# Will this change to a Trainium2 kernel pass its check?

The kernel runs 3 model parts in a row (bertl, mixerl, mpt1b) on the 8 cores of one Trainium2 chip. It is written with Tile and Bass and kept as a source tree under src/, which a build step joins into one file. The check builds it, runs it in the instruction-level simulator with the race detector on, and compares the outputs with a reference. The source before the change passes.

## The change

~~~diff
--- a/src/bertl/attention.py
+++ b/src/bertl/attention.py
@@ -1,14 +1,11 @@
 from src.bertl import inproj, probs, scores
 from src.common.order import run, weave
 from src.common.section import Section
-def _qkv(k, b):
-    yield from inproj.queries_keys(k, b)
-    yield from inproj.values(k, b)
 def _uses(k, s, names, pairs):
     names = names + [n for n in sorted(k.used, key=str) if isinstance(n, str)]
     pairs = sorted({*pairs, *(n for n in k.used if not isinstance(n, str))})
     k.used.clear()
-    for line in (s.pe, s.act, s.dve):
+    for line in (s.pe, s.act, s.dve, s.pool):
         if line.n:
             s.ends(line.last(), *(k.a[n] for n in names), *(k.a.pairs[i] for i in pairs))
 def columns_early(k):
@@ -18,24 +15,32 @@
     k.free[7] = s.dve.mark(nc.vector.tensor_copy(out=a["cols0"][:], in_=out))
     s.act.wait(k.free[7])
 def head(k, b):
-    names = [f"x{j}" for j in range(5 * b, 5 * b + 5)] + [f"xT{b}", "ident", "wq", "wk", "wv", "cols0", "q", "kk", "v", "bv"]
+    names = [f"x{j}" for j in range(5 * b, 5 * b + 5)] + [f"xT{b}", "ident", "wq", "wk", "wv", "cols0", "v", "bv"]
     with Section(k, f"head{b}") as s:
         if b == 0:
-            for j in range(5):
+            for j in range(3):
                 inproj.flip_tile(k, j)
             columns_early(k)
-            run(_qkv(k, 0))
+            run(inproj.queries_keys(k, 0, 0))
+            for j in range(3, 5):
+                inproj.flip_tile(k, j)
+            run(inproj.queries_keys(k, 0, 320))
+            scores.split(k, 0)
+            run(inproj.values(k, 0))
         else:
             other = scores.both(k, 0, ((0, 4), (4, 1)))
             for j in range(5, 10):
                 inproj.flip_tile(k, j, dve=False)
                 run(other, 1)
-            weave(inproj.queries_keys(k, 1), other, 2)
+            weave(inproj.queries_keys(k, 1, 0), other, 2)
+            weave(inproj.queries_keys(k, 1, 320), other, 2)
+            scores.split(k, 1)
             weave(inproj.values(k, 1), other, 1)
             run(other)
-            names += ["part", "row"]
-        _uses(k, s, names + (["nm"] if b else ["vecs0"]), range(4))
-NAMES = ["q", "kk", "v", "row", "ones"]
+            names += ["part"]
+        _uses(k, s, names + QK + (["nm"] if b else ["vecs0"]), range(4))
+QK = ["q0", "q1", "kk", "k0", "k1"]
+STEP = ["q0", "q1", "k0", "k1", "v"]
 NORM = ["ls", "rec"]
 def block0(k):
     with Section(k, "block0") as s:
@@ -43,15 +48,15 @@
         weave(probs.mixed(k, 0, 0, 3, k.a["mixA"], 0), other)
         weave(probs.mixed(k, 0, 3, 2, k.a["mixA"], 3), other)
         run(other)
-        _uses(k, s, NAMES + NORM + ["nm", "part", "ident", "mixA"], [2, 3])
+        _uses(k, s, STEP + NORM + ["kk", "nm", "part", "ident", "mixA"], [2, 3])
 def tile5(k):
     with Section(k, "tile5") as s:
         run(probs.mixed(k, 1, 0, 1, k.a["mixA"], 5))
-        _uses(k, s, NAMES + NORM + ["mixA"], [2])
+        _uses(k, s, STEP + NORM + ["mixA"], [2])
 def group_b(k, steps):
     if k.mix_b is None:
         k.mix_b = probs.mixed(k, 1, 1, 4, k.a["mixB"], 0)
     with Section(k, "group_b") as s:
         run(k.mix_b, steps)
-        _uses(k, s, NAMES + ([] if steps else NORM + ["mixB"]), [2])
+        _uses(k, s, STEP + ([] if steps else NORM + ["mixB"]), [2])
 
--- a/src/bertl/inproj.py
+++ b/src/bertl/inproj.py
@@ -24,20 +24,19 @@
 def turn(k):
     k.turns += 1
     return 4 + k.turns % 2
-def queries_keys(k, b):
+def queries_keys(k, b, c0):
     nc, a, s = k.nc, k.a, k.s
-    for c0, tiles in ((0, 3), (320, 5)):
-        for w, bias, out in (("wq", "b_q", "q"), ("wk", "b_k", "kk")):
-            i = turn(k)
-            bank = a.bank(i)[:, :320]
-            s.pe.wait(k.free[i], *(m for j in range(tiles) for m in k.xt_ready[5 * b + j]))
-            for n in range(8):
-                mm = nc.tensor.matmul(bank, lhsT=a[w][:, n, :], rhs=a[f"xT{b}"][:, n, c0 : c0 + 320], start=n == 0, stop=n == 7)
-            s.act.wait(s.pe.mark(mm))
-            col = a["cols0"][:, COL[bias] : COL[bias] + 1]
-            k.free[i] = s.act.mark(nc.scalar.activation(out=a[out][:, b * 640 + c0 : b * 640 + c0 + 320], in_=bank, func=ACT.Identity, bias=col))
-            k.qk_ready[b] = k.free[i]
-            yield
+    for w, bias, out in (("wq", "b_q", "q0"), ("wk", "b_k", "kk")):
+        i = turn(k)
+        bank = a.bank(i)[:, :320]
+        s.pe.wait(k.free[i], *(m for j in range(5 if c0 else 3) for m in k.xt_ready[5 * b + j]))
+        for n in range(8):
+            mm = nc.tensor.matmul(bank, lhsT=a[w][:, n, :], rhs=a[f"xT{b}"][:, n, c0 : c0 + 320], start=n == 0, stop=n == 7)
+        s.act.wait(s.pe.mark(mm))
+        col = a["cols0"][:, COL[bias] : COL[bias] + 1]
+        k.free[i] = s.act.mark(nc.scalar.activation(out=a[out][:, b * 640 + c0 : b * 640 + c0 + 320], in_=bank, func=ACT.Identity, bias=col))
+        k.qk_ready[b] = k.free[i]
+        yield
 def values(k, b):
     nc, a, s = k.nc, k.a, k.s
     for t0, n in ((0, 4), (4, 1)):
@@ -51,9 +50,10 @@
             if t < n - 1:
                 yield
         s.dve.wait(s.pe.mark(mm))
-        bias = a["bv"][:].unsqueeze(1).broadcast_to([128, n, 128])
-        src = bank[:, : n * 128].rearrange("p (t e) -> p t e", t=n)
-        k.free[i] = s.dve.mark(nc.vector.tensor_tensor(out=a["v"][:, 5 * b + t0 : 5 * b + t0 + n, :], in0=src, in1=bias, op=ALU.add))
+        src = bank[:, : n * 128].rearrange("p (t h e) -> p t h e", t=n, h=2)
+        bias = a["bv"][:].rearrange("p (h e) -> p h e", h=2).unsqueeze(1).broadcast_to([128, n, 2, 64])
+        dst = a["v"][:, 5 * b + t0 : 5 * b + t0 + n, :].rearrange("p t (x e) -> p t x e", x=4)[:, :, 0:4:3, :]
+        k.free[i] = s.dve.mark(nc.vector.tensor_tensor(out=dst, in0=src, in1=bias, op=ALU.add))
         k.v_ready[b] = k.free[i]
         yield
 
--- a/src/bertl/plan.py
+++ b/src/bertl/plan.py
@@ -24,19 +24,15 @@
     "wq": (150016, (128, 8, 128), BF, 0, 0),
     "wk": (152064, (128, 8, 128), BF, 0, 0),
     "wv": (154112, (128, 8, 128), BF, 0, 0),
-    "q": (156160, (128, 1280), BF, 0, 1),
-    "kk": (158720, (128, 1280), BF, 0, 1),
-    "v": (161280, (128, 10, 128), BF, 0, 1),
-    "nm": (163840, (128, 10, 128), BF, 0, 1),
-    "row": (166400, (128, 1280), BF, 0, 1),
-    "p0": (168960, (128, 2, 512), BF, 0, 1),
-    "p1": (171008, (128, 2, 512), BF, 0, 1),
-    "p2": (173056, (128, 2, 512), BF, 0, 1),
-    "p3": (150016, (128, 2, 512), BF, 1, 1),
-    "ls": (175104, (128, 512), F32, 0, 1),
-    "rec": (177152, (128, 512), F32, 0, 1),
-    "mixA": (179200, (128, 8, 96), BF, 0, 1),
-    "mixB": (180736, (128, 8, 64), BF, 0, 1),
+    "q0": (156160, (128, 1280), BF, 0, 1),
+    "q1": (158720, (128, 1280), BF, 0, 1),
+    "kk": (161280, (128, 1280), BF, 0, 1),
+    "k0": (163840, (128, 1280), BF, 0, 1),
+    "k1": (166400, (128, 1280), BF, 0, 1),
+    "v": (168960, (128, 10, 256), BF, 0, 1),
+    "nm": (174080, (128, 10, 128), BF, 0, 1),
+    "mixA": (176640, (128, 8, 96), BF, 0, 1),
+    "mixB": (178176, (128, 8, 64), BF, 0, 1),
     "xbA": (183808, (96, 1024), F32, 0, 1),
     "xbB": (187904, (64, 1024), F32, 0, 1),
     "xoA": (192000, (96, 1024), BF, 0, 0),
@@ -51,6 +47,10 @@
 }
 for _i, _n in enumerate(("bo", "ga", "ba", "gm", "bm", "bd")):
     PLAN["r_" + _n] = (67584 + 2048 * _i, (96, 1024), BF, 0, 4 if _n in ("gm", "bm") else 2)
+for _i in range(4):
+    PLAN[f"p{_i}"] = (109056 + 2048 * _i, (128, 2, 512), BF, 1, 1)
+PLAN["ls"] = (117248, (128, 512), F32, 1, 1)
+PLAN["rec"] = (119296, (128, 512), F32, 1, 1)
 for _j in range(10):
     PLAN[f"x{_j}"] = (109056 + 2048 * _j, (128, 1024), BF, 0, 0)
 for _j in range(6):
--- a/src/bertl/probs.py
+++ b/src/bertl/probs.py
@@ -4,7 +4,6 @@
     nc, a = k.nc, k.a
     w = n * 128
     cols = slice((5 * b + t0) * 128, (5 * b + t0 + n) * 128)
-    av, su = a.bank(4)[:, :w], a.bank(5)[:, :w]
     steps = []
     for r in range(5 + LAG):
         s = k.s
@@ -14,11 +13,7 @@
             keys = slice((5 * b + r) * 128, (5 * b + r + 1) * 128)
             s.pe.wait(k.free[2 * i], k.row_ready[b])
             for h in range(2):
-                hp = slice(64 * h, 64 * h + 64)
-                nc.tensor.matmul(pair[:, h, :w], lhsT=a["kk"][hp, keys], rhs=a["q"][hp, cols], start=True, stop=False)
-            for h in range(2):
-                one = slice(64 * h, 64 * h + 1)
-                mm = nc.tensor.matmul(pair[:, h, :w], lhsT=a["ones"][one, :], rhs=a["row"][one, cols], start=False, stop=True)
+                mm = nc.tensor.matmul(pair[:, h, :w], lhsT=a[f"k{h}"][:, keys], rhs=a[f"q{h}"][:, cols], start=True, stop=True)
             slot = k.p_turn = (k.p_turn + 1) % 4
             k.used |= {f"p{slot}", i}
             s.act.wait(s.pe.mark(mm), k.p_free[slot])
@@ -27,25 +22,26 @@
             steps.append((e, slot))
         if r >= LAG:
             e, slot = steps[r - LAG]
-            p = a[f"p{slot}"]
             k.used.add(f"p{slot}")
             s.pe.wait(e, k.free[4], k.free[5], k.v_ready[b])
-            for out, lhsT in ((av, a["v"][:, 5 * b + r - LAG, :]), (su, a["ones"][:])):
-                for h in range(2):
-                    hp = slice(64 * h, 64 * h + 64)
-                    mm = nc.tensor.matmul(out[hp], lhsT=lhsT[:, hp], rhs=p[:, h, :w], start=r == LAG, stop=r == 4 + LAG)
+            for h in range(2):
+                lhsT = a["v"][:, 5 * b + r - LAG, 128 * h : 128 * h + 128]
+                mm = nc.tensor.matmul(a.bank(4 + h)[:, :w], lhsT=lhsT, rhs=a[f"p{slot}"][:, h, :w], start=r == LAG, stop=r == 4 + LAG)
             k.p_free[slot] = s.pe.mark(mm)
         yield
     s = k.s
     s.act.wait(k.p_free[slot])
-    k.free[5] = s.act.mark(nc.scalar.activation(out=a["ls"][:, :w], in_=su, func=ACT.Ln))
-    s.act.wait(k.free[5], k.free[4])
-    e = s.act.mark(nc.scalar.activation(out=a["rec"][:, :w], in_=a["ls"][:, :w], func=ACT.Exp, scale=-1.0))
-    s.dve.wait(e, k.p_free[slot])
+    ls, rec = a["ls"][:, :w], a["rec"][:, :w]
+    nc.scalar.activation(out=ls[0:64], in_=a.bank(4)[64:128, :w], func=ACT.Ln)
+    m = s.act.mark(nc.scalar.activation(out=ls[64:128], in_=a.bank(5)[0:64, :w], func=ACT.Ln))
+    s.act.wait(m, k.free[4], k.free[5])
+    e = s.act.mark(nc.scalar.activation(out=rec, in_=ls, func=ACT.Exp, scale=-1.0))
+    s.dve.wait(e)
     view = "p (j s q) -> p j s q"
     out = mix[:].rearrange("p s (j q) -> p j s q", q=16)[:, m0 : m0 + n]
-    k.free[4] = s.dve.mark(nc.vector.tensor_tensor(
-        out=out, in0=av.rearrange(view, s=8, q=16), in1=a["rec"][:, :w].rearrange(view, s=8, q=16), op=ALU.mult,
-    ))
+    for h in range(2):
+        hp = slice(64 * h, 64 * h + 64)
+        src = a.bank(4 + h)[hp, :w].rearrange(view, s=8, q=16)
+        k.free[4 + h] = s.dve.mark(nc.vector.tensor_tensor(out=out[hp], in0=src, in1=rec[hp].rearrange(view, s=8, q=16), op=ALU.mult))
     yield
 
--- a/src/bertl/scores.py
+++ b/src/bertl/scores.py
@@ -1,6 +1,13 @@
 from src.common.ctx import ALU, AX
+def split(k, b):
+    a, g, s = k.a, k.nc.gpsimd, k.s
+    c = slice(b * 640, (b + 1) * 640)
+    s.pool.wait(k.qk_ready[b])
+    for out, src in ((a["k0"][0:64, c], a["kk"][0:64, c]), (a["k1"][64:128, c], a["kk"][64:128, c]), (a["q1"][:, c], a["q0"][:, c])):
+        k.split_ready[b] = s.pool.mark(g.tensor_copy(out=out, in_=src))
+        s.pool.wait(k.split_ready[b])
 def maxima(k, b, i0, n):
-    nc, a, s = k.nc, k.a, k.s
+    nc, a = k.nc, k.a
     tiles = slice(5 * b + i0, 5 * b + i0 + n)
     keys = b * 640
     for i in range(n + 1):
@@ -8,14 +15,14 @@
             s, hp, bank = k.s, slice(64 * h, 64 * h + 64), a.bank(6 + h)
             s.pe.wait(k.free[6 + h], k.qk_ready[b])
             for t in range(n) if i == n else (i,):
-                lhsT = a["q"][hp, (5 * b + i0 + t) * 128 : (5 * b + i0 + t + 1) * 128]
+                lhsT = a["q0"][hp, (5 * b + i0 + t) * 128 : (5 * b + i0 + t + 1) * 128]
                 out, rhs = (bank, a["kk"][hp, keys : keys + 512]) if i < n else (bank[:, t * 128 : (t + 1) * 128], a["kk"][hp, keys + 512 : keys + 640])
                 mm = nc.tensor.matmul(out, lhsT=lhsT, rhs=rhs, start=True, stop=True)
             s.dve.wait(s.pe.mark(mm))
             if i < n:
-                out, src = a["part"][:, 5 * b + i0 + i, h, 0:1], bank
+                out, src = a["part"][:, 5 * b + i0 + i, 1 - h, 0:1], bank
             else:
-                out, src = a["part"][:, tiles, h, 1], bank[:, : n * 128].rearrange("p (t r) -> p t r", t=n)
+                out, src = a["part"][:, tiles, 1 - h, 1], bank[:, : n * 128].rearrange("p (t r) -> p t r", t=n)
             k.free[6 + h] = s.dve.mark(nc.vector.tensor_reduce(out=out, in_=src, axis=AX.X, op=ALU.max))
             yield
     s = k.s
@@ -25,8 +32,10 @@
     s.pe.wait(neg)
     for t in range(n):
         mm = nc.tensor.matmul(a.bank(6)[:, t * 128 : (t + 1) * 128], lhsT=a["nm"][:, 5 * b + i0 + t, :], rhs=a["ident"][:], start=True, stop=True)
-    s.act.wait(s.pe.mark(mm))
-    k.free[6] = s.act.mark(nc.scalar.copy(out=a["row"][:, (5 * b + i0) * 128 : (5 * b + i0 + n) * 128], in_=a.bank(6)[:, : n * 128]))
+    s.act.wait(s.pe.mark(mm), k.split_ready[b])
+    cols = slice((5 * b + i0) * 128, (5 * b + i0 + n) * 128)
+    nc.scalar.copy(out=a["q0"][64:65, cols], in_=a.bank(6)[64:65, : n * 128])
+    k.free[6] = s.act.mark(nc.scalar.copy(out=a["q1"][0:1, cols], in_=a.bank(6)[0:1, : n * 128]))
     k.row_ready[b] = k.free[6]
     yield
 def both(k, b, parts):
--- a/src/common/consts.py
+++ b/src/common/consts.py
@@ -8,7 +8,10 @@
         i = s.pool.mark(nc.gpsimd.affine_select(
             out=a["ident"][:], in_=a["ident"][:], compare_op=ALU.not_equal, fill=1.0, base=0, pattern=[[-1, 128]], channel_multiplier=1,
         ))
-        zeros = s.pool.mark(nc.gpsimd.memset(a["nm"][:], 0.0))
+        k0, k1 = a["k0"], a["k1"]
+        for ap, value in ((a["nm"][:], 0.0), (a["v"][:], 1.0), (k0[64:128], 0.0), (k1[0:64], 0.0), (k0[64:65], 1.0), (k1[0:1], 1.0)):
+            zeros = s.pool.mark(nc.gpsimd.memset(ap, value))
+            s.pool.wait(zeros)
         nc.vector.memset(a["ones"][:], 1.0)
         nc.vector.memset(a["selA"][:], 0.0)
         z2 = s.dve.mark(nc.vector.memset(a["selB"][:], 0.0))
@@ -20,7 +23,7 @@
             for j in range(tiles):
                 m = s.dve.mark(nc.vector.tensor_copy(out=a[name][:, j, 16 * j : 16 * j + 16], in_=a["s16"][:]))
         s.ends(m, *(a[n] for n in ("ident", "ones", "s16", "selA", "selB")))
-        s.ends(zeros, a["nm"])
+        s.ends(zeros, *(a[n] for n in ("nm", "v", "k0", "k1")))
 def columns(k, vecs, cols, bank):
     nc, a = k.nc, k.a
     at = a[vecs].shape[0]
--- a/src/common/ctx.py
+++ b/src/common/ctx.py
@@ -13,6 +13,6 @@
         self.turns = self.pair_turn = self.p_turn = self.unit = 0
         self.p_free = [None] * 4
         self.used = set()
-        self.xt_ready, self.qk_ready, self.v_ready, self.row_ready = {}, {}, {}, {}
+        self.xt_ready, self.qk_ready, self.v_ready, self.split_ready, self.row_ready = {}, {}, {}, {}, {}
         self.mix_b = None
 
--- a/src/mixerl/plan.py
+++ b/src/mixerl/plan.py
@@ -7,12 +7,12 @@
     "r_gt": (79872, (96, 1024), BF, 0, 4),
     "r_bt": (81920, (96, 1024), BF, 0, 4),
     "r_bcd": (83968, (96, 1024), BF, 0, 4),
-    "h": (183808, (96, 1024), BF, 3, 3),
-    "ht": (185856, (128, 6, 128), BF, 2, 3),
-    "h1": (187392, (128, 4, 128), BF, 3, 3),
-    "o2": (188416, (128, 6, 128), BF, 3, 3),
-    "ot": (189952, (96, 1024), BF, 2, 3),
-    "x1m": (192000, (96, 1024), F32, 3, 4),
+    "ht": (4544, (128, 6, 128), BF, 1, 3),
+    "ot": (194048, (96, 1024), BF, 1, 3),
+    "x1m": (183808, (96, 1024), F32, 3, 4),
+    "h": (187904, (96, 1024), BF, 3, 3),
+    "h1": (189952, (128, 4, 128), BF, 3, 3),
+    "o2": (190976, (128, 6, 128), BF, 3, 3),
     "n1": (196096, (96, 1024), BF, 3, 4),
     "n1T": (203264, (128, 2, 8, 48), BF, 3, 4),
     "alln0": (88576, (128, 8, 8, 48), BF, 3, 4),
~~~

## Review

The change moves attention tiles in the SBUF plan, adds gpsimd copies, and drops the row tile. Which files make up src, so that placement, semaphores and section code can be opened?

~~~text
$ wc -l src/*
    1 src/NAME
   56 src/bertl/attention.py
    6 src/bertl/config.py
   58 src/bertl/inproj.py
   33 src/bertl/loads.py
   61 src/bertl/plan.py
   50 src/bertl/probs.py
  100 src/bertl/rows.py
   34 src/bertl/scores.py
  206 src/build.py
   37 src/common/arena.py
   32 src/common/consts.py
   17 src/common/ctx.py
   21 src/common/exchange.py
   27 src/common/flip.py
   11 src/common/layout.py
   37 src/common/mlp.py
   26 src/common/norms.py
   10 src/common/order.py
   14 src/common/plan.py
   45 src/common/section.py
   35 src/common/stream.py
    6 src/main.py
   45 src/mixerl/channels.py
    6 src/mixerl/config.py
    7 src/mixerl/loads.py
   26 src/mixerl/plan.py
   41 src/mixerl/tokens.py
    3 src/mpt1b/config.py
    6 src/mpt1b/loads.py
   16 src/mpt1b/plan.py
   54 src/mpt1b/rows.py
  156 src/schedule.py
 1283 total
~~~

The diff changes the entries for queries, keys, v, p, ls and rec in src/bertl/plan.py. Which tiles, with which offsets and phases, does the old plan hold around them?

~~~text
$ cat -n src/bertl/plan.py | sed -n '1,80p'
1	from src.common.ctx import BF, F32
2	PLAN = {
3	    "part": (4384, (128, 10, 2, 2), F32, 0, 1),
4	    "bv": (4544, (128, 128), BF, 0, 0),
5	    "wo": (34816, (128, 8, 1024), BF, 0, 1),
6	    "hi": (34816, (96, 1024), BF, 2, 3),
7	    "lo": (36864, (96, 1024), BF, 2, 3),
8	    "hidB": (38912, (128, 4, 4, 128), BF, 3, 4),
9	    "wu": (51200, (128, 8, 512), BF, 0, 3),
10	    "wd": (59392, (128, 4, 1024), BF, 0, 4),
11	    "recvA": (86016, (128, 8, 96), BF, 0, 1),
12	    "recvB": (87552, (128, 8, 64), BF, 0, 1),
13	    "y0B": (86016, (64, 1024), BF, 4, 4),
14	    "allxA0": (88576, (128, 8, 8, 48), BF, 0, 2),
15	    "allxA1": (94720, (128, 8, 8, 48), BF, 0, 2),
16	    "allxB": (100864, (128, 8, 8, 64), BF, 1, 3),
17	    "xT0": (129536, (128, 8, 640), BF, 0, 0),
18	    "xT1": (139776, (128, 8, 640), BF, 0, 0),
19	    "s": (133632, (128, 1024), F32, 1, 2),
20	    "t": (137728, (128, 1024), F32, 1, 4),
21	    "s2": (141824, (128, 1024), F32, 1, 4),
22	    "x1TA": (145920, (128, 2, 8, 48), BF, 1, 1),
23	    "t2": (145920, (128, 1024), F32, 2, 4),
24	    "wq": (150016, (128, 8, 128), BF, 0, 0),
25	    "wk": (152064, (128, 8, 128), BF, 0, 0),
26	    "wv": (154112, (128, 8, 128), BF, 0, 0),
27	    "q": (156160, (128, 1280), BF, 0, 1),
28	    "kk": (158720, (128, 1280), BF, 0, 1),
29	    "v": (161280, (128, 10, 128), BF, 0, 1),
30	    "nm": (163840, (128, 10, 128), BF, 0, 1),
31	    "row": (166400, (128, 1280), BF, 0, 1),
32	    "p0": (168960, (128, 2, 512), BF, 0, 1),
33	    "p1": (171008, (128, 2, 512), BF, 0, 1),
34	    "p2": (173056, (128, 2, 512), BF, 0, 1),
35	    "p3": (150016, (128, 2, 512), BF, 1, 1),
36	    "ls": (175104, (128, 512), F32, 0, 1),
37	    "rec": (177152, (128, 512), F32, 0, 1),
38	    "mixA": (179200, (128, 8, 96), BF, 0, 1),
39	    "mixB": (180736, (128, 8, 64), BF, 0, 1),
40	    "xbA": (183808, (96, 1024), F32, 0, 1),
41	    "xbB": (187904, (64, 1024), F32, 0, 1),
42	    "xoA": (192000, (96, 1024), BF, 0, 0),
43	    "xoB": (194048, (64, 1024), BF, 0, 0),
44	    "nrmB": (192000, (64, 1024), BF, 1, 2),
45	    "nrmA": (196096, (96, 1024), BF, 1, 1),
46	    "r_bab": (198144, (96, 1024), F32, 0, 2),
47	    "x1TB": (202240, (128, 8, 64), BF, 2, 2),
48	    "hidA0": (203264, (128, 4, 3, 128), BF, 2, 2),
49	    "hidA1": (206336, (128, 4, 3, 128), BF, 2, 2),
50	    "y0A": (209408, (96, 1024), BF, 2, 4),
51	}
52	for _i, _n in enumerate(("bo", "ga", "ba", "gm", "bm", "bd")):
53	    PLAN["r_" + _n] = (67584 + 2048 * _i, (96, 1024), BF, 0, 4 if _n in ("gm", "bm") else 2)
54	for _j in range(10):
55	    PLAN[f"x{_j}"] = (109056 + 2048 * _j, (128, 1024), BF, 0, 0)
56	for _j in range(6):
57	    PLAN[f"part{_j}"] = (109056 + 2048 * _j, (128, 1024), BF, 2, 3)
58	    PLAN[f"rp{_j}"] = (121344 + 2048 * _j, (128, 1024), BF, 1, 3)
59	for _j in range(4):
60	    PLAN[f"part{6 + _j}"] = (43008 + 2048 * _j, (128, 1024), BF, 3, 4)
61	    PLAN[f"rp{6 + _j}"] = (100864 + 2048 * _j, (128, 1024), BF, 4, 4)
~~~

The diff moves h, ht, h1, o2, ot, x1m in src/mixerl/plan.py. Which other tiles does that plan hold?

~~~text
$ cat -n src/mixerl/plan.py | sed -n '1,60p'
1	from src.common.ctx import BF, F32
2	PLAN = {
3	    "wtu": (6144, (128, 6, 512), BF, 0, 4),
4	    "wtd": (12288, (128, 4, 768), BF, 0, 4),
5	    "cwu": (18432, (128, 8, 512), BF, 0, 4),
6	    "cwd": (26624, (128, 4, 1024), BF, 0, 4),
7	    "r_gt": (79872, (96, 1024), BF, 0, 4),
8	    "r_bt": (81920, (96, 1024), BF, 0, 4),
9	    "r_bcd": (83968, (96, 1024), BF, 0, 4),
10	    "h": (183808, (96, 1024), BF, 3, 3),
11	    "ht": (185856, (128, 6, 128), BF, 2, 3),
12	    "h1": (187392, (128, 4, 128), BF, 3, 3),
13	    "o2": (188416, (128, 6, 128), BF, 3, 3),
14	    "ot": (189952, (96, 1024), BF, 2, 3),
15	    "x1m": (192000, (96, 1024), F32, 3, 4),
16	    "n1": (196096, (96, 1024), BF, 3, 4),
17	    "n1T": (203264, (128, 2, 8, 48), BF, 3, 4),
18	    "alln0": (88576, (128, 8, 8, 48), BF, 3, 4),
19	    "alln1": (94720, (128, 8, 8, 48), BF, 3, 4),
20	    "mhid0": (109056, (128, 4, 3, 128), BF, 4, 4),
21	    "mhid1": (112128, (128, 4, 3, 128), BF, 4, 4),
22	    "y1": (204800, (96, 1024), BF, 4, 5),
23	}
24	for _j, _at in enumerate((67584, 69632, 71680, 77824, 133632, 135680)):
25	    PLAN[f"mpart{_j}"] = (115200 + 2048 * _j, (128, 1024), BF, 4, 4)
26	    PLAN[f"mrp{_j}"] = (_at, (128, 1024), BF, 3, 4)
~~~

The plans give tuples of offset, shape, type and two numbers that are likely phases. How does the arena use these two numbers, and how does it order reuse?

~~~text
$ cat -n src/common/arena.py | sed -n '1,37p'
1	from src.common.ctx import BF, F32
2	BASE = 16512
3	SIZE = 212800
4	BYTES = {BF: 2, F32: 4}
5	def plan_of(layers):
6	    plan = {}
7	    for rows in layers:
8	        for name, row in rows.items():
9	            assert name not in plan, name
10	            plan[name] = row
11	    return plan
12	def check(plan):
13	    spans = []
14	    for name, (off, shape, dt, first, last) in plan.items():
15	        size = BYTES[dt]
16	        for n in shape[1:]:
17	            size *= n
18	        assert off % 32 == 0 and off + size <= SIZE, (name, off, size)
19	        spans.append((off, off + size, first, last, name))
20	    spans.sort()
21	    for i, (lo, hi, first, last, name) in enumerate(spans):
22	        for lo2, hi2, first2, last2, name2 in spans[i + 1 :]:
23	            if lo2 >= hi:
24	                break
25	            assert last < first2 or last2 < first, f"{name} [{lo}, {hi}) and {name2} [{lo2}, {hi2}) share bytes in one phase"
26	class Arena:
27	    def __init__(self, nc, plan):
28	        check(plan)
29	        self.nc, self.plan, self.placed = nc, plan, {}
30	        self.pairs = [nc.alloc_psum_tensor(f"pair{i}", [128, 2, 512], F32) for i in range(4)]
31	    def __getitem__(self, name):
32	        if name not in self.placed:
33	            off, shape, dt, _, _ = self.plan[name]
34	            self.placed[name] = self.nc.alloc_sbuf_tensor_at(name, list(shape), dt, offset=BASE + off)
35	        return self.placed[name]
36	    def bank(self, i):
37	        return self.pairs[i // 2][:, i % 2, :]
~~~

How do sections, marks, waits and ends work, and what does ends do with a tile list?

~~~text
$ cat -n src/common/section.py | sed -n '1,45p'
1	class Line:
2	    def __init__(self, section, eng, sem):
3	        self.section, self.eng, self.sem, self.n, self.seen = section, eng, sem, 0, {}
4	    def mark(self, inst):
5	        inst.then_inc(self.sem, 1)
6	        self.n += 1
7	        return self, self.n
8	    def wait(self, *marks):
9	        for m in marks:
10	            if m is not None and m[0].section is self.section and self.seen.get(m[0], 0) < m[1]:
11	                self.eng.wait_ge(m[0].sem, m[1])
12	                self.seen[m[0]] = m[1]
13	    def last(self):
14	        return (self, self.n) if self.n else None
15	class Sems:
16	    def __init__(self, tc):
17	        names = ("pe", "act", "dve", "pool")
18	        self.sets = [{n: tc.alloc_semaphore(f"{n}_{i}") for n in names} for i in range(3)]
19	        self.turn = 0
20	    def take(self):
21	        self.turn += 1
22	        return self.sets[self.turn % len(self.sets)]
23	class Section:
24	    def __init__(self, k, name):
25	        self.k, self.name = k, name
26	    def __enter__(self):
27	        nc, sems = self.k.nc, self.k.sems.take()
28	        self.pe = Line(self, nc.tensor, sems["pe"])
29	        self.act = Line(self, nc.scalar, sems["act"])
30	        self.dve = Line(self, nc.vector, sems["dve"])
31	        self.pool = Line(self, nc.gpsimd, sems["pool"])
32	        self.done = {}
33	        self.k.s = self
34	        self.guard = self.k.tc.tile_critical(name=self.name, done=self.done)
35	        self.guard.__enter__()
36	        return self
37	    def ends(self, mark, *tensors):
38	        if mark[0].section is self:
39	            self.done.setdefault((mark[0].sem, mark[1]), []).extend(t[:] for t in tensors)
40	    def __exit__(self, *exc):
41	        if exc[0] is None:
42	            for line in (self.pe, self.act, self.dve, self.pool):
43	                if line.n:
44	                    self.done.setdefault((line.sem, line.n), [])
45	        return self.guard.__exit__(*exc)
~~~

The change rewrites the score maxima and bias row. How do the maxima, the negation into nm and the row copy run in the old lines?

~~~text
$ cat -n src/bertl/scores.py | sed -n '1,34p'
1	from src.common.ctx import ALU, AX
2	def maxima(k, b, i0, n):
3	    nc, a, s = k.nc, k.a, k.s
4	    tiles = slice(5 * b + i0, 5 * b + i0 + n)
5	    keys = b * 640
6	    for i in range(n + 1):
7	        for h in range(2):
8	            s, hp, bank = k.s, slice(64 * h, 64 * h + 64), a.bank(6 + h)
9	            s.pe.wait(k.free[6 + h], k.qk_ready[b])
10	            for t in range(n) if i == n else (i,):
11	                lhsT = a["q"][hp, (5 * b + i0 + t) * 128 : (5 * b + i0 + t + 1) * 128]
12	                out, rhs = (bank, a["kk"][hp, keys : keys + 512]) if i < n else (bank[:, t * 128 : (t + 1) * 128], a["kk"][hp, keys + 512 : keys + 640])
13	                mm = nc.tensor.matmul(out, lhsT=lhsT, rhs=rhs, start=True, stop=True)
14	            s.dve.wait(s.pe.mark(mm))
15	            if i < n:
16	                out, src = a["part"][:, 5 * b + i0 + i, h, 0:1], bank
17	            else:
18	                out, src = a["part"][:, tiles, h, 1], bank[:, : n * 128].rearrange("p (t r) -> p t r", t=n)
19	            k.free[6 + h] = s.dve.mark(nc.vector.tensor_reduce(out=out, in_=src, axis=AX.X, op=ALU.max))
20	            yield
21	    s = k.s
22	    s.dve.wait(k.free[6], k.free[7])
23	    dst = a["nm"][:, tiles, :].rearrange("p t (h z) -> p t h z", h=2)[:, :, :, 0]
24	    neg = s.dve.mark(nc.vector.tensor_reduce(out=dst, in_=a["part"][:, tiles], axis=AX.X, op=ALU.max, negate=True))
25	    s.pe.wait(neg)
26	    for t in range(n):
27	        mm = nc.tensor.matmul(a.bank(6)[:, t * 128 : (t + 1) * 128], lhsT=a["nm"][:, 5 * b + i0 + t, :], rhs=a["ident"][:], start=True, stop=True)
28	    s.act.wait(s.pe.mark(mm))
29	    k.free[6] = s.act.mark(nc.scalar.copy(out=a["row"][:, (5 * b + i0) * 128 : (5 * b + i0 + n) * 128], in_=a.bank(6)[:, : n * 128]))
30	    k.row_ready[b] = k.free[6]
31	    yield
32	def both(k, b, parts):
33	    for i0, n in parts:
34	        yield from maxima(k, b, i0, n)
~~~

The change rewrites probabilities and the value product. Which banks, waits and slots do the old lines use?

~~~text
$ cat -n src/bertl/probs.py | sed -n '1,50p'
1	from src.common.ctx import ACT, ALU
2	LAG = 2
3	def mixed(k, b, t0, n, mix, m0):
4	    nc, a = k.nc, k.a
5	    w = n * 128
6	    cols = slice((5 * b + t0) * 128, (5 * b + t0 + n) * 128)
7	    av, su = a.bank(4)[:, :w], a.bank(5)[:, :w]
8	    steps = []
9	    for r in range(5 + LAG):
10	        s = k.s
11	        if r < 5:
12	            i = k.pair_turn = (k.pair_turn + 1) % 2
13	            pair = a.pairs[i]
14	            keys = slice((5 * b + r) * 128, (5 * b + r + 1) * 128)
15	            s.pe.wait(k.free[2 * i], k.row_ready[b])
16	            for h in range(2):
17	                hp = slice(64 * h, 64 * h + 64)
18	                nc.tensor.matmul(pair[:, h, :w], lhsT=a["kk"][hp, keys], rhs=a["q"][hp, cols], start=True, stop=False)
19	            for h in range(2):
20	                one = slice(64 * h, 64 * h + 1)
21	                mm = nc.tensor.matmul(pair[:, h, :w], lhsT=a["ones"][one, :], rhs=a["row"][one, cols], start=False, stop=True)
22	            slot = k.p_turn = (k.p_turn + 1) % 4
23	            k.used |= {f"p{slot}", i}
24	            s.act.wait(s.pe.mark(mm), k.p_free[slot])
25	            e = s.act.mark(nc.scalar.activation(out=a[f"p{slot}"][:, :, :w], in_=pair[:, :, :w], func=ACT.Exp, scale=0.125))
26	            k.free[2 * i] = k.free[2 * i + 1] = e
27	            steps.append((e, slot))
28	        if r >= LAG:
29	            e, slot = steps[r - LAG]
30	            p = a[f"p{slot}"]
31	            k.used.add(f"p{slot}")
32	            s.pe.wait(e, k.free[4], k.free[5], k.v_ready[b])
33	            for out, lhsT in ((av, a["v"][:, 5 * b + r - LAG, :]), (su, a["ones"][:])):
34	                for h in range(2):
35	                    hp = slice(64 * h, 64 * h + 64)
36	                    mm = nc.tensor.matmul(out[hp], lhsT=lhsT[:, hp], rhs=p[:, h, :w], start=r == LAG, stop=r == 4 + LAG)
37	            k.p_free[slot] = s.pe.mark(mm)
38	        yield
39	    s = k.s
40	    s.act.wait(k.p_free[slot])
41	    k.free[5] = s.act.mark(nc.scalar.activation(out=a["ls"][:, :w], in_=su, func=ACT.Ln))
42	    s.act.wait(k.free[5], k.free[4])
43	    e = s.act.mark(nc.scalar.activation(out=a["rec"][:, :w], in_=a["ls"][:, :w], func=ACT.Exp, scale=-1.0))
44	    s.dve.wait(e, k.p_free[slot])
45	    view = "p (j s q) -> p j s q"
46	    out = mix[:].rearrange("p s (j q) -> p j s q", q=16)[:, m0 : m0 + n]
47	    k.free[4] = s.dve.mark(nc.vector.tensor_tensor(
48	        out=out, in0=av.rearrange(view, s=8, q=16), in1=a["rec"][:, :w].rearrange(view, s=8, q=16), op=ALU.mult,
49	    ))
50	    yield
~~~

The change splits queries_keys by column half. Which banks, waits and ready marks do the old projection lines use?

~~~text
$ cat -n src/bertl/inproj.py | sed -n '1,58p'
1	from src.bertl.config import COL
2	from src.common.ctx import ACT, ALU
3	def flip_tile(k, j, dve=True):
4	    nc, a, s = k.nc, k.a, k.s
5	    x, out = a[f"x{j}"], a[f"xT{j // 5}"]
6	    c = slice(j % 5 * 128, (j % 5 + 1) * 128)
7	    k.xt_ready[j] = []
8	    for half in range(2):
9	        i = 2 * (j % 2) + half
10	        bank = a.bank(i)
11	        s.pe.wait(k.free[i])
12	        for n in range(4):
13	            f = 4 * half + n
14	            mm = nc.tensor.matmul(bank[:, n * 128 : (n + 1) * 128], lhsT=x[:, f::8], rhs=a["ident"][:], start=True, stop=True)
15	        full = s.pe.mark(mm)
16	        src, dst = bank.rearrange("p (n t) -> p n t", n=4), out[:, 4 * half : 4 * half + 4, c]
17	        if half and dve:
18	            s.dve.wait(full)
19	            k.free[i] = s.dve.mark(nc.vector.tensor_copy(out=dst, in_=src))
20	        else:
21	            s.act.wait(full)
22	            k.free[i] = s.act.mark(nc.scalar.copy(out=dst, in_=src))
23	        k.xt_ready[j].append(k.free[i])
24	def turn(k):
25	    k.turns += 1
26	    return 4 + k.turns % 2
27	def queries_keys(k, b):
28	    nc, a, s = k.nc, k.a, k.s
29	    for c0, tiles in ((0, 3), (320, 5)):
30	        for w, bias, out in (("wq", "b_q", "q"), ("wk", "b_k", "kk")):
31	            i = turn(k)
32	            bank = a.bank(i)[:, :320]
33	            s.pe.wait(k.free[i], *(m for j in range(tiles) for m in k.xt_ready[5 * b + j]))
34	            for n in range(8):
35	                mm = nc.tensor.matmul(bank, lhsT=a[w][:, n, :], rhs=a[f"xT{b}"][:, n, c0 : c0 + 320], start=n == 0, stop=n == 7)
36	            s.act.wait(s.pe.mark(mm))
37	            col = a["cols0"][:, COL[bias] : COL[bias] + 1]
38	            k.free[i] = s.act.mark(nc.scalar.activation(out=a[out][:, b * 640 + c0 : b * 640 + c0 + 320], in_=bank, func=ACT.Identity, bias=col))
39	            k.qk_ready[b] = k.free[i]
40	            yield
41	def values(k, b):
42	    nc, a, s = k.nc, k.a, k.s
43	    for t0, n in ((0, 4), (4, 1)):
44	        i = turn(k)
45	        bank = a.bank(i)
46	        s.pe.wait(k.free[i], *(m for j in range(5) for m in k.xt_ready[5 * b + j]))
47	        for t in range(n):
48	            for f in range(8):
49	                lhsT = a[f"xT{b}"][:, f, (t0 + t) * 128 : (t0 + t + 1) * 128]
50	                mm = nc.tensor.matmul(bank[:, t * 128 : (t + 1) * 128], lhsT=lhsT, rhs=a["wv"][:, f, :], start=f == 0, stop=f == 7)
51	            if t < n - 1:
52	                yield
53	        s.dve.wait(s.pe.mark(mm))
54	        bias = a["bv"][:].unsqueeze(1).broadcast_to([128, n, 128])
55	        src = bank[:, : n * 128].rearrange("p (t e) -> p t e", t=n)
56	        k.free[i] = s.dve.mark(nc.vector.tensor_tensor(out=a["v"][:, 5 * b + t0 : 5 * b + t0 + n, :], in0=src, in1=bias, op=ALU.add))
57	        k.v_ready[b] = k.free[i]
58	        yield
~~~

The change touches the section drivers. What does the old attention.py do in full?

~~~text
$ cat -n src/bertl/attention.py | sed -n '1,56p'
1	from src.bertl import inproj, probs, scores
2	from src.common.order import run, weave
3	from src.common.section import Section
4	def _qkv(k, b):
5	    yield from inproj.queries_keys(k, b)
6	    yield from inproj.values(k, b)
7	def _uses(k, s, names, pairs):
8	    names = names + [n for n in sorted(k.used, key=str) if isinstance(n, str)]
9	    pairs = sorted({*pairs, *(n for n in k.used if not isinstance(n, str))})
10	    k.used.clear()
11	    for line in (s.pe, s.act, s.dve):
12	        if line.n:
13	            s.ends(line.last(), *(k.a[n] for n in names), *(k.a.pairs[i] for i in pairs))
14	def columns_early(k):
15	    nc, a, s = k.nc, k.a, k.s
16	    out = a.bank(7)[:, :22]
17	    s.dve.wait(s.pe.mark(nc.tensor.matmul(out, lhsT=a["vecs0"][:], rhs=a["ident"][:22, :22], start=True, stop=True)))
18	    k.free[7] = s.dve.mark(nc.vector.tensor_copy(out=a["cols0"][:], in_=out))
19	    s.act.wait(k.free[7])
20	def head(k, b):
21	    names = [f"x{j}" for j in range(5 * b, 5 * b + 5)] + [f"xT{b}", "ident", "wq", "wk", "wv", "cols0", "q", "kk", "v", "bv"]
22	    with Section(k, f"head{b}") as s:
23	        if b == 0:
24	            for j in range(5):
25	                inproj.flip_tile(k, j)
26	            columns_early(k)
27	            run(_qkv(k, 0))
28	        else:
29	            other = scores.both(k, 0, ((0, 4), (4, 1)))
30	            for j in range(5, 10):
31	                inproj.flip_tile(k, j, dve=False)
32	                run(other, 1)
33	            weave(inproj.queries_keys(k, 1), other, 2)
34	            weave(inproj.values(k, 1), other, 1)
35	            run(other)
36	            names += ["part", "row"]
37	        _uses(k, s, names + (["nm"] if b else ["vecs0"]), range(4))
38	NAMES = ["q", "kk", "v", "row", "ones"]
39	NORM = ["ls", "rec"]
40	def block0(k):
41	    with Section(k, "block0") as s:
42	        other = scores.both(k, 1, ((0, 1), (1, 4)))
43	        weave(probs.mixed(k, 0, 0, 3, k.a["mixA"], 0), other)
44	        weave(probs.mixed(k, 0, 3, 2, k.a["mixA"], 3), other)
45	        run(other)
46	        _uses(k, s, NAMES + NORM + ["nm", "part", "ident", "mixA"], [2, 3])
47	def tile5(k):
48	    with Section(k, "tile5") as s:
49	        run(probs.mixed(k, 1, 0, 1, k.a["mixA"], 5))
50	        _uses(k, s, NAMES + NORM + ["mixA"], [2])
51	def group_b(k, steps):
52	    if k.mix_b is None:
53	        k.mix_b = probs.mixed(k, 1, 1, 4, k.a["mixB"], 0)
54	    with Section(k, "group_b") as s:
55	        run(k.mix_b, steps)
56	        _uses(k, s, NAMES + ([] if steps else NORM + ["mixB"]), [2])
~~~

Bytes: p0 to p3, ls and rec now lie on x0 to x5 (109056 to 121344); ht lies on bv, ot on xoB, o2 on nrmB, x1m on xbA. ht ends at 6080 (4544 plus 6 times 128 times 2), below wtu at 6144. Other hazards: split copies against row writes into q0 and q1, entry waits without pool, swapped part and nm halves, partition-shifted Ln. The guard of a section is tile_critical. What do the docs say on done, semaphores and in-section ordering?

~~~text
$ grep -rnE 'tile_critical|same engine|race detector' docs
(library or docs, not printed)
~~~

The docs grep pointed to docs/trainium-docs/programming-models/02-tile.md. What waits does a section take at entry, engine by engine, and what does done cover?

~~~text
$ cat -n docs/trainium-docs/programming-models/02-tile.md | sed -n '112,180p'
(library or docs, not printed)
~~~

The tile page says that with done= Tile holds a body instruction back until earlier work on that instruction's tensors is done, and that tensors placed by alloc_sbuf_tensor_at on shared bytes under different names are ordered at the edges of a body, so the moved bytes are likely guarded if every tile is listed. The Ln from 64 to 0 stays open. Does the changed kernel pass the check?

## Verdict

1. The change puts keys, queries and maxima row into 128-row operands, fills k0, k1 and q1 by Pool copies, and moves tiles.
2. Memory: p0 to rec take 109056 to 121344, over x0 to x5, ending where rp0 begins. ht ends at 6080, below wtu at 6144. v ends at 174080, where nm begins. o2 ends at 192512, below ot at 194048. The arena checks phases; Tile orders aliases at section edges, and the new lists name q0, q1, k0, k1, v, ls, rec and Pool's mark.
3. Row against split: the row copies name split_ready, but Line.wait skips it as a mark of an earlier section. Block 0's split ends in head0 and its rows come in head1, so Tile orders that pair. Maxima of head 1 read q0 rows 64 to 127 before row 64 is overwritten, since ScalarE waits for the later PE mark.
4. Values: part index 1-h puts head 0's maximum in row 64 and head 1's in row 0, matching the ones in k0 and k1; the zeros cancel the other half. v holds ones in columns 64 to 191, so bank 4 has sums in 64 to 127 and bank 5 in 0 to 63, as Ln reads them.
5. Banks 4 and 5: DVE waits for the Exp, which follows the Ln pair; PE waits for both free marks.
6. Semaphores: after each copy of split and each memset of the new loop Pool waits for its own mark; done counts include Pool, and waits point backward, so no cycle shows.
7. Open: the partition shift in Ln and one mark covering two ScalarE instructions. Both are likely harmless. Likely passes.

Forecast: passes.

## The check

~~~text
tile_stack_bertl_mixerl_mpt1b.py: 31 modules, 1122 lines
Relative error of output 0 in the simulator: 3.112e-03
Relative error of output 1 in the simulator: 4.536e-03
Relative error of output 2 in the simulator: 5.285e-03
1 passed
~~~

## What the pass rests on

The check passed with relative errors of 3.112e-03, 4.536e-03 and 5.285e-03. ScalarE's wait for split_ready in maxima guards no pair inside one section, since split runs in head0 and head1 and the rows of the same block in a later section (head1 and block0). Does the kernel need Pool's wait for qk_ready before the split copies?

In split, the wait of Pool for qk_ready is the one order between the ScalarE activations that write q0 and kk and the Pool copies that read them in the same section. Tile adds no wait between the instructions of a section's body, and in head0 Pool's copies have besides it only waits for earlier work and for Pool's own marks. Without it Pool should copy kk and q0 while they are still unwritten, so the check should stop on an uninitialized read of kk, or the race detector should name a Pool read against an Activation write.

~~~diff
--- a/src/bertl/scores.py
+++ b/src/bertl/scores.py
@@ -2,7 +2,6 @@
 def split(k, b):
     a, g, s = k.a, k.nc.gpsimd, k.s
     c = slice(b * 640, (b + 1) * 640)
-    s.pool.wait(k.qk_ready[b])
     for out, src in ((a["k0"][0:64, c], a["kk"][0:64, c]), (a["k1"][64:128, c], a["kk"][64:128, c]), (a["q1"][:, c], a["q0"][:, c])):
         k.split_ready[b] = s.pool.mark(g.tensor_copy(out=out, in_=src))
         s.pool.wait(k.split_ready[b])
~~~

The build should pass and the run should fail in head0 at the first Pool copy from kk to k0, likely as an uninitialized read of kk, otherwise as a RaceCondition on kk between Pool and ScalarE.

~~~text
tile_stack_bertl_mixerl_mpt1b.py: 31 modules, 1121 lines
E   concourse.bass_interp.WorkerRaceCondition: Worker process crashed during simulation: 1 (exit code 1), 2 (exit code 1), 3 (exit code 1), 4 (exit code 1), 5 (exit code 1), 6 (exit code 1), 7 (exit code 1), 8 (exit code 1)
E   Worker 1 raised bass_rust.RaceCondition: Single-core race (core 0)
E   READ(timed_kernel/kk_457) without proper synchronization with prior op WRITE(timed_kernel/kk_457) which is Activation instruction #11, but this READ is only synchronized with Activation instructions through #0.
E   Prior Instruction I-458 : ACT Activation wait:S[pe_2]>=9 out=[dt.bfloat16@timed_kernel/kk_457_set:[[1280, 128], [1, 320]]] in=[dt.float32@pair2_set:[[1024, 128], [1, 320]], dt.float32@timed_kernel/cols0_430_set+1:[[22, 128], [1, 1]], 1, 0] func=ActivationFunctionType.Identity  update:S[act_2]++1 layer=timed_kernel
E   Current Instruction I-509 :  PL TensorCopy wait:S[pool_1]>=8 out=[dt.bfloat16@timed_kernel/k0_105_set:[[1280, 64], [1, 640]]] in=[dt.bfloat16@timed_kernel/kk_457_set:[[1280, 64], [1, 640]]]  update:S[pool_2]++1 layer=timed_kernel
E   Prior WRITE AP: PhysicalAccessPattern(ap=[[1280, 128], [1, 320]], offset=0, dtype=dt.bfloat16, dynamic_ap_info=None, memref='timed_kernel/kk_457', memsetref='timed_kernel/kk_457_set', shape_register=None, bass_ap=None)
E   Current READ AP: PhysicalAccessPattern(ap=[[1280, 64], [1, 640]], offset=0, dtype=dt.bfloat16, dynamic_ap_info=None, memref='timed_kernel/kk_457', memsetref='timed_kernel/kk_457_set', shape_register=None, bass_ap=None)
E   Shadow view of prior WRITE:140
E   Shadow view of current READ:155
E   Prior Instruction Traceback:
E     File "test_sim_stack_bertl_mixerl_mpt1b.py", line 1161, in test_tile_stack_bertl_mixerl_mpt1b
E       _rtest()
E     File "test_sim_stack_bertl_mixerl_mpt1b.py", line 867, in test_tile_stack_bertl_mixerl_mpt1b
E       _ret = tile_stack_bertl_mixerl_mpt1b_kernel(tc, ins, outs)
E     File "src/main.py:6, in tile_stack_bertl_mixerl_mpt1b_kernel
E       schedule__run(tc, ins, outs)
E     File "src/schedule.py:34, in schedule__run
E       schedule__first_link(k)
E     File "src/schedule.py:52, in schedule__first_link
E       bertl_attention__head(k, 0)
E     File "src/bertl/attention.py:24, in bertl_attention__head
E       common_order__run(bertl_inproj__queries_keys(k, 0, 0))
E     File "src/common/order.py:4, in common_order__run
E       if next(steps, common_order___END) is common_order___END:
E     File "src/bertl/inproj.py:37, in bertl_inproj__queries_keys
E       k.free[i] = s.act.mark(nc.scalar.activation(out=a[out][:, b * 640 + c0 : b * 640 + c0 + 320], in_=bank, func=common_ctx__ACT.Identity, bias=col))
E   Current Instruction Traceback:
E     File "test_sim_stack_bertl_mixerl_mpt1b.py", line 1161, in test_tile_stack_bertl_mixerl_mpt1b
E       _rtest()
E     File "test_sim_stack_bertl_mixerl_mpt1b.py", line 867, in test_tile_stack_bertl_mixerl_mpt1b
E       _ret = tile_stack_bertl_mixerl_mpt1b_kernel(tc, ins, outs)
E     File "src/main.py:6, in tile_stack_bertl_mixerl_mpt1b_kernel
E       schedule__run(tc, ins, outs)
E     File "src/schedule.py:34, in schedule__run
E       schedule__first_link(k)
E     File "src/schedule.py:52, in schedule__first_link
E       bertl_attention__head(k, 0)
E     File "src/bertl/attention.py:28, in bertl_attention__head
E       bertl_scores__split(k, 0)
E     File "src/bertl/scores.py:6, in bertl_scores__split
E       k.split_ready[b] = s.pool.mark(g.tensor_copy(out=out, in_=src))
E   caused by RuntimeError: in instruction I-509: OpDebugInfo(OpDebugInfoData { op_name: None, tensorizer_id: None, filename: Some("tile_stack_bertl_mixerl_mpt1b.py"), lineno: Some(273), bass_funcname: Some("bertl_scores__split"), kernel_name: Some("test_tile_stack_bertl_mixerl_mpt1b:timed_kernel"), 
E   (The other workers' errors are in this exception's `raised`, and on stderr.)
1 failed
~~~

## Why

In src/bertl/scores.py, split has Pool copy kk and q0 into k0, k1 and q1 after waiting for qk_ready, the mark of the last ScalarE activation that queries_keys in src/bertl/inproj.py issued for that block. The changed kernel passed. With that wait removed, the check stopped with RaceCondition: Pool's read of kk in head0 was not ordered after a ScalarE activation that writes part of it. The runs do not isolate the moved tiles, the swapped part halves or the Ln that reads partitions 64 to 127 and writes 0 to 63.

In head0, reads of a tile that another engine writes in that section, such as PE's reads of xT0, held where the reader waited for the writer's mark, and Pool's read of kk failed once its wait was removed.

Read before the verdict: src/bertl/plan.py:1-80, src/mixerl/plan.py:1-60, src/common/arena.py:1-37, src/common/section.py:1-45, src/bertl/scores.py:1-34, src/bertl/probs.py:1-50, src/bertl/inproj.py:1-58, src/bertl/attention.py:1-56, docs/trainium-docs/programming-models/02-tile.md:112-180.
